# Will this change to a Trainium2 kernel pass its check?

The kernel runs 3 model parts in a row (wan, longf, mobilellm) on the 8 cores of one Trainium2 chip. It is written with Tile and Bass and kept as a source tree under src/, which a build step joins into one file. The check builds it, runs it in the instruction-level simulator with the race detector on, and compares the outputs with a reference. The source before the change passes.

## The change

~~~diff
--- a/src/common/exchange.py
+++ b/src/common/exchange.py
@@ -78,6 +78,17 @@
                 engine.wait_ge(t.line.sent, t.leave)
             engine.clobber_nop([engine.lower_ap(s if _is_ap(s) else s[:]) for s in srcs])
             engine.nop().then_inc(gone, 1)
+    def clear(self, tiles):
+        cleared = self.local("cleared")
+        with self.tc.tile_critical(done={(cleared, 1): tiles}):
+            for t in tiles:
+                last = self.nc.gpsimd.memset(t[:], 0.0)
+            last.then_inc(cleared, 1)
+            self.nc.gpsimd.wait_ge(cleared, 1)
+    def hello(self, arena):
+        dst, src = arena.next("hello"), arena.next("hello")
+        self.nc.gpsimd.memset(src[:], 0.0)
+        return self.swap("hello", dst, src)
     def swap(self, name, dst, src, line=None):
         return self.post(name, lambda r: [Send(r ^ 1, dst[:], src[:])], [dst], [src], line=line)
     def pair_lines(self, n):
--- a/src/common/stream.py
+++ b/src/common/stream.py
@@ -31,10 +31,11 @@
             load.issue(self.tc, slot, self.sems[place])
             self.issued += 1
             self.slots[load.name] = slot
-    def hold(self, net, t):
+    def hold(self, net, *ts):
         here = net.local("held")
         with self.tc.tile_critical(done={(here, 1): []}):
-            self.tc.nc.sync.wait_ge(t.line.recv, t.arrive)
+            for t in ts:
+                self.tc.nc.sync.wait_ge(t.line.recv, t.arrive)
             self.tc.nc.sync.nop().then_inc(here, 1)
     def get(self, name, off=0, parts=128, shape=None):
         while name not in self.slots:
--- a/src/longf/qkv.py
+++ b/src/longf/qkv.py
@@ -4,10 +4,8 @@
 from src.longf.config import KT, OWN, SCALE, T, TILE
 RING = (0, 1, 2, 3)
 def halo_buffers(ctx):
-    a, nc = ctx.arena, ctx.nc
-    ctx.l_k_in, ctx.l_v_in = ([a.next(n) for _ in range(2)] for n in ("l_k_in", "l_v_in"))
-    for t in (*ctx.l_k_in, *ctx.l_v_in):
-        nc.gpsimd.memset(t[:], 0.0)
+    ctx.l_k_in, ctx.l_v_in = ([ctx.arena.next(n) for _ in range(2)] for n in ("l_k_in", "l_v_in"))
+    ctx.net.clear([*ctx.l_k_in, *ctx.l_v_in])
 def _halo(ctx, name, own, dst):
     def table(r):
         g, s = divmod(r, 2)
--- a/src/mobilellm/layer.py
+++ b/src/mobilellm/layer.py
@@ -12,8 +12,7 @@
     yield
 def clear_first(ctx):
     ctx.m_kv_in = [ctx.arena.next("m_kv_in") for _ in range(3)]
-    for t in ctx.m_kv_in:
-        ctx.nc.gpsimd.memset(t[:], 0.0)
+    ctx.net.clear(ctx.m_kv_in)
 def clear_shares(ctx):
     ctx.nc.gpsimd.memset(ctx.arena["m_both"][:], 0.0)
 def send_third(ctx, c):
--- a/src/schedule.py
+++ b/src/schedule.py
@@ -20,6 +20,7 @@
 from src.wan import layer as wan
 from src.wan import output as wan_output
 from src.wan import plan as wan_plan
+from src.wan import start as wan_start
 def run(tc, ins, outs, sbuf, psum):
     nc = tc.nc
     stages = wan_plan.STAGES + longf_plan.STAGES + mobilellm_plan.STAGES
@@ -28,6 +29,7 @@
     ctx.net, ctx.tables = Net(tc), Tables(nc)
     holds = [nc.dram_tensor(f"y{i}_hold", shape, BF16) for i, shape in enumerate(([1024, 1536], [640, 768]))]
     with tc.manual_schedule():
+        wan_start.tokens(ctx)
         ctx.rank = nc.partition_id()
         ctx.stream = Stream(tc, arena, wan_plan.loads(ins, ctx.rank) + longf_plan.loads(ins) + mobilellm_plan.loads(ins), "w_up.4")
         ctx.consts = consts.Consts(ctx)
--- a/src/wan/layer.py
+++ b/src/wan/layer.py
@@ -2,31 +2,24 @@
 from src.wan import attention, cross, ffn, ln1, mod, proj, reduce, source, start
 from src.wan.config import HEADS, T
 from src.wan.proj import TURN
-def begin(ctx, clear_first, fetch_more):
-    a = ctx.arena
+def begin(ctx):
     start.inputs(ctx)
     mod.activate(ctx)
-    clear_first(ctx)
-    ctx.stream.ahead(3)
+    ctx.stream.ahead(2)
+    hello = ctx.net.hello(ctx.arena)
     start.vectors(ctx)
-    ctx.stream.ahead(4)
-    start.source_vectors(ctx)
-    start.memory_rows(ctx)
-    ctx.stream.ahead(3)
-    start.more_vectors(ctx)
-    fetch_more()
     ctx.consts.cast()
     mod.condition(ctx)
-    res = [a.next("x0h") for _ in range(2)]
     for t in range(2):
         ln1.stats(ctx, t)
-    ln1.normalize(ctx, 0)
-    drain(mod.own_part(ctx, ["w_mod_a"]))
-    ln1.normalize(ctx, 1)
+    norm, own = [ln1.normalize(ctx, t) for t in range(2)], mod.own_part(ctx, ["w_mod_a"])
+    play((norm[0], 1), (norm[1], 1), (own, None))
+    ctx.stream.hold(ctx.net, hello, ctx.mod_sent[2])
+    ctx.stream.ahead(3)
+    play((norm[0], None), (norm[1], None))
     start.products(ctx)
     drain(mod.land(ctx, 0, ctx.nc.tensor))
     ln1.modulate(ctx)
-    return res
 def after_keys(ctx, res):
     start.rotary(ctx)
     yield
@@ -35,7 +28,7 @@
         yield
     start.source_products(ctx)
     yield
-def keys(ctx):
+def keys(ctx, fetch_more):
     a, nc, vec = ctx.arena, ctx.nc, ctx.vecs["early"]
     sq, sums = a.next("sq"), []
     def done(j, xg):
@@ -45,6 +38,13 @@
     yield from proj.heads(ctx, "w_k", lambda k: a["hT"][:, :, k, :], lambda i: vec.col("g_kn", i), lambda i: a["bg"][:, 6 + i:7 + i],
                           lambda i: vec.col("b_k", i), sq, done)
     t = proj.post_key_sums(ctx, "kstat", sq, "kstat", "kstat_in")
+    ctx.stream.hold(ctx.net, t)
+    ctx.stream.ahead(2)
+    start.memory_rows(ctx)
+    start.source_vectors(ctx)
+    ctx.stream.ahead(3)
+    start.more_vectors(ctx)
+    fetch_more()
     yield
     rk = a.next("rk")
     proj.key_scale(ctx, "kstat", t, "kstat", "kstat_in", rk)
@@ -53,10 +53,11 @@
         nc.vector.tensor_mul(a["k_own"][:, 2 * j:2 * j + 2, :], sums[j][:], wide)
     ctx.k_sent = ctx.net.gather("k", *ctx.k_in, a["k_own"])
     yield
-def values(ctx):
+def values(ctx, clear_first):
     a = ctx.arena
     yield from proj.values(ctx, "w_v", lambda t, k: a["hT"][:, t, k, :], a["v_own"])
     ctx.v_sent = ctx.net.gather("v", *ctx.v_in, a["v_own"])
+    clear_first(ctx)
     yield
 def queries(ctx):
     a, nc, vec = ctx.arena, ctx.nc, ctx.vecs["early"]
@@ -82,8 +83,9 @@
 def run(ctx, clear_first, fetch_more, prepare, half_done):
     a, net, nc = ctx.arena, ctx.net, ctx.nc
     ctx.k_in, ctx.v_in, ctx.sums = [a.next("k_in") for _ in range(3)], [a.next("v_in") for _ in range(3)], {}
-    res = begin(ctx, clear_first, fetch_more)
-    k, v, small = keys(ctx), values(ctx), after_keys(ctx, res)
+    res = [a.next("x0h") for _ in range(2)]
+    begin(ctx)
+    k, v, small = keys(ctx, fetch_more), values(ctx, clear_first), after_keys(ctx, res)
     play((k, 1), (small, 1), (k, HEADS + 1), (small, 1), (v, 2), (k, None), (v, None), (small, 1), (queries(ctx), None), (small, None))
     ctx.stream.hold(net, ctx.arrivals[-1])
     drain(mod.own_part(ctx, ["w_mod_b.0", "w_mod_b.1"]), source_positions(ctx))
--- a/src/wan/ln1.py
+++ b/src/wan/ln1.py
@@ -5,15 +5,17 @@
 from src.wan.mod import mod
 RING = (4, 5, 6, 7)
 def stats(ctx, t):
-    row_stats(ctx, ctx.arena["mv"][:, t, :], ctx.arena["bn"][:, t], ctx.arena["x_rows"][:, t, :], EPS)
+    row_stats(ctx, ctx.arena["mv"][:, t, :], ctx.arena["bn"][:, t], ctx.arena[f"x_rows{t}"][:], EPS)
 def normalize(ctx, t):
     nc, a = ctx.nc, ctx.arena
-    x, n, mv, nT = a["x_rows"], a["n_rows"], a["mv"], a["nT"]
-    nc.vector.tensor_scalar(n[:, t, :], x[:, t, :], mv[:, t, 0:1], mv[:, t, 1:2], op0=ALU.subtract, op1=ALU.mult)
-    rows_to_cols(ctx, RING, n[:, t], KT, lambda k0, m, ps: nc.vector.tensor_copy(nT[:, t, k0:k0 + m, :], ps[:, :, :]), 6)
+    x, n, mv, nT = a[f"x_rows{t}"], a["n_rows"], a["mv"], a["nT"]
+    nc.vector.tensor_scalar(n[:, t, :], x[:], mv[:, t, 0:1], mv[:, t, 1:2], op0=ALU.subtract, op1=ALU.mult)
+    yield
+    rows_to_cols(ctx, RING, n[:, t], KT, lambda k0, m, ps: (nc.scalar.copy if k0 else nc.vector.tensor_copy)(nT[:, t, k0:k0 + m, :], ps[:, :, :]), 6)
+    yield
 def residual(ctx, t, half_res):
     nc = ctx.nc
-    rows_to_cols(ctx, RING, ctx.arena["x_rows"][:, t], KT, lambda k0, m, ps: nc.scalar.mul(half_res[:, k0:k0 + m, :], ps[:, :, :], 0.5), 6)
+    rows_to_cols(ctx, RING, ctx.arena[f"x_rows{t}"], KT, lambda k0, m, ps: nc.scalar.mul(half_res[:, k0:k0 + m, :], ps[:, :, :], 0.5), 6)
 def modulate(ctx):
     nc, a = ctx.nc, ctx.arena
     nT, h, plus = a["nT"], a["hT"], a["mod_plus"]
--- a/src/wan/plan.py
+++ b/src/wan/plan.py
@@ -16,7 +16,7 @@
         Buf("mod_own", (128, 6), F32, s, "w_att", copies=2), Buf("mod_rows", (6, 128), F32, s, "w_att", copies=2),
         Buf("mods_rows", (48, 128), F32, s, "w_att", copies=2), Buf("mods", (128, 72), F32, s, "w_down"),
         Buf("mod_plus", (128, 2, KT), F32, s, "w_up"), Buf("mod_bias", (128, 3, KT), F32, s, "w_down"),
-        Buf("x_rows", (128, 2, 1536), BF16, s, "w_q"), Buf("n_rows", (128, 2, 1536), BF16, s, "w_mod"),
+        *(Buf(f"x_rows{t}", (128, 1536), BF16, s, "w_q") for t in range(2)), Buf("hello", (1, 8), F32, s, "m_out", copies=2), Buf("n_rows", (128, 2, 1536), BF16, s, "w_mod"),
         Buf("bn", (128, 2, 3, 6), F32, s, s), Buf("mv", (128, 2, 2), F32, s, s),
         Buf("nT", (128, 2, KT, 128), BF16, s, "w_mod"),
         Buf("mem_rows", (128, 2, 1536), BF16, s, "w_mem"), Buf("memT", (128, KT, MEM), BF16, "w_q", "w_mem"),
--- a/src/wan/start.py
+++ b/src/wan/start.py
@@ -3,11 +3,13 @@
 from src.common.vectors import Vectors
 from src.wan.config import KT
 RING = (4, 5, 6, 7)
+def tokens(ctx):
+    for t in range(2):
+        x = ctx.arena[f"x_rows{t}"]
+        fetch(ctx, ctx.nc.sync, f"x{t}", [(x[:], ctx.ins["wan_x"][128 * t:128 * t + 128, :])], [x])
 def inputs(ctx):
     nc, a, ins = ctx.nc, ctx.arena, ctx.ins
     fetch(ctx, nc.scalar, "cond", [(a["cond_rows"][:], ins["wan_cond"].rearrange("o (t p) -> (o t) p", p=128))], [a["cond_rows"]])
-    x = a["x_rows"]
-    fetch(ctx, nc.scalar, "x", [(x[:, t, :], ins["wan_x"][128 * t:128 * t + 128, :]) for t in range(2)], [x])
     ctx.vecs["b_mod"] = Vectors(ctx, "b_", [("b_mod", ins["wan_b_mod"])], nc.scalar)
 def vectors(ctx):
     ctx.vecs["early"] = Vectors(ctx, "e_", [(n, ctx.ins["wan_" + n]) for n in ("b_q", "b_k", "g_qn", "g_kn")], ctx.nc.scalar)
~~~

## Review

The change adds clear and hello, lets hold wait for several transfers, splits x_rows and moves fetches. How do post, wait_ge, line.sent, leave, recv and arrive work, and which engine runs the posts?

~~~text
$ cat -n src/common/exchange.py | sed -n '1,80p'
1	from dataclasses import dataclass
2	from concourse.replica_groups import get_cc_xor_peer_info
3	N_ARMS = 128
4	RANKS = 8
5	@dataclass
6	class Send:
7	    to: int
8	    out: object
9	    src: object
10	    engines: int = 16
11	    def count(self, rank):
12	        return min(self.engines, 16 if (self.to ^ rank) < 4 else 8)
13	@dataclass
14	class Line:
15	    recv: object
16	    sent: object
17	    arrived: int = 0
18	    left: int = 0
19	@dataclass
20	class Transfer:
21	    line: Line
22	    arrive: int
23	    leave: int
24	    dsts: list
25	    srcs: list
26	def _mask(full, n):
27	    bits = [b for b in range(16) if full >> b & 1][:n]
28	    return sum(1 << b for b in bits)
29	class Net:
30	    def __init__(self, tc):
31	        self.tc, self.nc, self.open, self.shared = tc, tc.nc, {}, {}
32	        self.lines, self.turn, self.pairs = 0, 0, [[], []]
33	    def _peer(self, arm, rank, to, n):
34	        p = get_cc_xor_peer_info(arm.logical, rank ^ to, node_id_4=arm.node_id_4)
35	        return dict(pid=p.peer_pid, routing_id=p.peer_routing_id, dma_engine_mask=_mask(p.peer_dma_mask, n))
36	    def local(self, name):
37	        if name not in self.shared:
38	            self.shared[name] = self.tc.alloc_semaphore("net_" + name)
39	        return self.shared[name]
40	    def line(self, name):
41	        self.lines += 1
42	        return Line(*(self.tc.alloc_semaphore(f"{name}{self.lines}_{end}", fresh=True) for end in ("recv", "sent")))
43	    def post(self, name, table, dsts, srcs, after=None, line=None):
44	        nc = self.nc
45	        sends = {r: table(r) for r in range(RANKS)}
46	        arrive = {r: sum(s.count(q) for q in sends for s in sends[q] if s.to == r) for r in range(RANKS)}
47	        leave = {r: sum(s.count(r) for s in sends[r]) for r in range(RANKS)}
48	        line = line or self.line(name)
49	        all_in, all_out = max(arrive.values()), max(leave.values())
50	        line.arrived, line.left = line.arrived + all_in, line.left + all_out
51	        t = Transfer(line, line.arrived, line.left, dsts, srcs)
52	        posted = self.local("posted")
53	        with self.tc.tile_critical(done={(posted, 1): srcs + dsts}):
54	            if after is not None:
55	                nc.gpsimd.wait_ge(after.line.recv, after.arrive)
56	            for arm in nc.gpsimd.switch_core_id(n=N_ARMS):
57	                r = arm.logical % RANKS
58	                for s in sends[r]:
59	                    nc.gpsimd.remote_dma(s.out, s.src, remote_sem=line.recv, local_sem=line.sent, **self._peer(arm, r, s.to, s.count(r)))
60	                for sem, short in ((line.recv, all_in - arrive[r]), (line.sent, all_out - leave[r])):
61	                    if short:
62	                        nc.gpsimd.sem_inc(sem, short)
63	            nc.gpsimd.nop().then_inc(posted, 1)
64	        self.open[name] = t
65	        return t
66	    def land(self, t, engine):
67	        here = self.local(f"here_{engine.engine.name}")
68	        with self.tc.tile_critical(done={(here, 1): t.dsts}):
69	            engine.wait_ge(t.line.recv, t.arrive)
70	            engine.clobber_nop([engine.lower_ap(d if _is_ap(d) else d[:]) for d in t.dsts])
71	            engine.nop().then_inc(here, 1)
72	        t.dsts = []
73	    def retire(self, engine, *names):
74	        ts = [self.open.pop(name) for name in names]
75	        srcs, gone = [s for t in ts for s in t.srcs], self.local(f"gone_{engine.engine.name}")
76	        with self.tc.tile_critical(done={(gone, 1): srcs}):
77	            for t in ts:
78	                engine.wait_ge(t.line.sent, t.leave)
79	            engine.clobber_nop([engine.lower_ap(s if _is_ap(s) else s[:]) for s in srcs])
80	            engine.nop().then_inc(gone, 1)
~~~

Exchange.py 43 to 65 puts remote_dma, the sem_inc calls and the posted nop on gpsimd; land and retire wait on the engine passed in. Hazards named: a second wait_ge(cleared, 1) already met by the first increment; sync held ahead of needed loads; late clears against peer writes; moved bytes. Wan/plan.py is where the change splits x_rows and adds hello. Which stages, buffers and weight loads does the WAN plan list, and in what order?

~~~text
$ cat -n src/wan/plan.py | sed -n '1,80p'
1	from concourse import bass
2	from src.common.arena import Buf
3	from src.common.stream import Load, tall
4	from src.common.types import BF16, F32
5	from src.wan.config import FF_OWN, KT, MEM, T, UP_TILES
6	STAGES = ["w_start", "w_mod", "w_kv", "w_q", "w_mem", "w_att", "w_cross", "w_ln2", "w_up", "w_down", "w_out"]
7	def bufs():
8	    s = "w_start"
9	    return [
10	        Buf("cond_rows", (12, 128), BF16, s, s), Buf("condT", (128, 12), BF16, s, "w_att"),
11	        Buf("b_vrows", (72, 128), BF16, s, s), Buf("b_vcols", (128, 72), F32, s, "w_att"),
12	        Buf("e_vrows", (24, 128), BF16, s, "w_mod"), Buf("e_vcols", (128, 24), F32, s, "w_q"),
13	        Buf("w_vrows", (96, 128), BF16, s, "w_mem"), Buf("w_vcols", (128, 96), F32, s, "w_down"),
14	        Buf("s_vrows", (8, 128), BF16, s, "w_mem"), Buf("s_vcols", (128, 8), F32, s, "w_mem"),
15	        Buf("bg", (128, 12), F32, s, "w_q"), Buf("gg", (128, 2), F32, s, "w_mem"), Buf("bg_source", (128, 2), F32, s, "w_mem"),
16	        Buf("mod_own", (128, 6), F32, s, "w_att", copies=2), Buf("mod_rows", (6, 128), F32, s, "w_att", copies=2),
17	        Buf("mods_rows", (48, 128), F32, s, "w_att", copies=2), Buf("mods", (128, 72), F32, s, "w_down"),
18	        Buf("mod_plus", (128, 2, KT), F32, s, "w_up"), Buf("mod_bias", (128, 3, KT), F32, s, "w_down"),
19	        Buf("x_rows", (128, 2, 1536), BF16, s, "w_q"), Buf("n_rows", (128, 2, 1536), BF16, s, "w_mod"),
20	        Buf("bn", (128, 2, 3, 6), F32, s, s), Buf("mv", (128, 2, 2), F32, s, s),
21	        Buf("nT", (128, 2, KT, 128), BF16, s, "w_mod"),
22	        Buf("mem_rows", (128, 2, 1536), BF16, s, "w_mem"), Buf("memT", (128, KT, MEM), BF16, "w_q", "w_mem"),
23	        Buf("ck_part", (128, 2, MEM), BF16, "w_mem", "w_att"), Buf("cv_part", (128, 2, 192), BF16, "w_mem", "w_att"),
24	        Buf("ck_sq", (128, 2, MEM), BF16, "w_mem", "w_mem"), Buf("ck_sum", (1, MEM), F32, "w_mem", "w_att"), Buf("ck_sums", (8, MEM), F32, s, "w_att"),
25	        Buf("x0h", (128, KT, 128), BF16, s, "w_cross", copies=2), Buf("x2h", (128, 2, KT, 128), BF16, "w_up", "l_in"),
26	        Buf("hT", (128, 2, KT, 128), BF16, "w_mod", "w_q"),
27	        Buf("cs_rows", (128, 2, 2, 64), BF16, s, "w_kv"), Buf("cs_twice", (128, 2, 2, 128), BF16, s, "w_kv"),
28	        Buf("cosT", (128, T), F32, s, "w_q"), Buf("sinT", (128, T), F32, s, "w_q"),
29	        Buf("xg", (128, 2, T), BF16, "w_kv", "w_q", copies=3), Buf("sq", (128, 6, T), BF16, "w_kv", "w_q"),
30	        Buf("t1", (128, 2, T), F32, "w_kv", "w_q", copies=2), Buf("t3", (128, 2, T), F32, "w_kv", "w_kv", copies=3),
31	        Buf("kstat", (128, T), F32, "w_kv", "w_q"), Buf("kstat_in", (128, T), F32, s, "w_kv"),
32	        Buf("rk", (128, T), F32, "w_kv", "w_att", copies=2),
33	        Buf("qstat", (128, 2), F32, s, "w_down"), Buf("qstat_in", (128, 2), F32, s, "w_down"), Buf("rq", (128, 2), F32, s, "w_down"),
34	        Buf("ck", (128, 6, MEM), BF16, s, "w_ln2"), Buf("cv", (128, 2, 768), BF16, s, "w_ln2"),
35	        Buf("k_own", (128, 6, T), BF16, "w_kv", "w_att"), Buf("k_in", (128, 6, T), BF16, s, "w_att", copies=3),
36	        Buf("v_own", (128, 2, 768), BF16, "w_kv", "w_att"), Buf("v_in", (128, 2, 768), BF16, s, "w_att", copies=3),
37	        Buf("qT", (128, 6, T), BF16, "w_q", "w_att"),
38	        Buf("p", (128, 1024), BF16, "w_att", "w_ln2", copies=3),
39	        Buf("pT", (128, 8, 128), BF16, "w_att", "w_ln2", copies=2),
40	        Buf("st", (128, 8), F32, s, "w_down", copies=6),
41	        Buf("mixT", (128, 6, 128), BF16, "w_att", "w_up", copies=2),
42	        Buf("x1", (128, KT, 128), BF16, "w_att", "w_ln2", copies=2), Buf("x2", (128, KT, 128), BF16, "w_cross", "w_up", copies=2),
43	        Buf("part", (128, 4, 128), BF16, "w_att", "l_qkv", copies=6),
44	        Buf("in_o", (128, 4, 128), BF16, "w_q", "w_cross", copies=6),
45	        Buf("in_co", (128, 4, 128), BF16, "w_att", "w_up", copies=6),
46	        Buf("in_down", (128, 4, 128), BF16, "w_ln2", "l_qkv", copies=6),
47	        Buf("cqT", (128, 6, 128), BF16, "w_att", "w_ln2", copies=2), Buf("csq", (128, 6, 128), BF16, "w_att", "w_cross", copies=1),
48	        Buf("cstat", (128, 1), F32, s, "w_down", copies=2), Buf("cstat_in", (128, 1), F32, s, "w_down", copies=2),
49	        Buf("rc", (128, 1), F32, s, "w_down", copies=2),
50	        Buf("mean", (128, 128), F32, "w_ln2", "w_up", copies=2), Buf("rstd", (128, 128), F32, "w_ln2", "w_up", copies=2),
51	        Buf("sq2", (128, KT, 128), BF16, "w_ln2", "w_up"),
52	        Buf("h2T", (128, KT, 128), BF16, "w_ln2", "w_up", copies=2),
53	        Buf("hid", (128, UP_TILES, T), BF16, "w_up", "w_down"),
54	        Buf("x3T", (128, KT, T), BF16, "w_down", "l_qkv"), Buf("x3b", (128, 8, 6, 32), BF16, "w_down", "l_att"),
55	        Buf("y_rows", (128, 2, 1536), BF16, "w_out", "m_out"),
56	    ]
57	def loads(ins, rank):
58	    out = [Load("w_mod_a", ((0, 128, (12, 384)), None, tall(ins["wan_w_mod"], bass.ds(rank * 384, 384))))]
59	    def tall12(w, c, n=384):
60	        out.append(Load(f"{w}.{c}", ((0, 128, (12, n)), None, tall(ins["wan_" + w], slice(384 * c, 384 * c + n)))))
61	    for w in ("w_k", "w_v", "w_q"):
62	        for c in range(2):
63	            tall12(w, c)
64	    for c in range(2):
65	        at = bass.ds(rank * 768 + 3072 + 384 * c, 384)
66	        out.append(Load(f"w_mod_b.{c}", ((0, 128, (12, 384)), None, tall(ins["wan_w_mod"], at))))
67	    out.append(Load("w_ckv", ((0, 128, (12, 192)), None, tall(ins["wan_w_ck"], slice(0, 192))),
68	                    ((12 * 192, 128, (12, 192)), None, tall(ins["wan_w_cv"], slice(0, 192)))))
69	    for w in ("w_o", "w_cq", "w_co"):
70	        for c in range(2):
71	            if w == "w_cq":
72	                tall12(w, c)
73	            else:
74	                out.append(Load(f"{w}.{c}", ((0, 128, (6, 768)), None, tall(ins["wan_" + w], slice(768 * c, 768 * c + 768)))))
75	    for c in range(6):
76	        tall12("w_up", c, min(384, FF_OWN - 384 * c))
77	    down = ins["wan_w_down"]
78	    for c in range(6):
79	        cols = slice(256 * c, 256 * c + 256)
80	        out.append(Load(f"w_down.{c}", ((0, 128, (17, 256)), None, tall(down[0:17 * 128, :], cols)),
~~~

By the plan's order, w_mod_a is loaded before the first hold, w_k.1 and both w_v parts before the second. Now mod_sent[2] in the new hold: what sets it?

~~~text
$ cat -n src/wan/mod.py | sed -n '1,53p'
1	from src.common.matmul import accumulate
2	from src.common.tables import SILU
3	from src.common.types import ACT, ALU, BF16, F32
4	from src.common.exchange import RANKS, Send
5	from src.wan.config import KT
6	RING = (4, 5, 6, 7)
7	def condition(ctx):
8	    nc, a = ctx.nc, ctx.arena
9	    ps = ctx.banks.take(RING, (128, 12), BF16)
10	    nc.tensor.transpose(ps[:], a["cond_rows"][:], ctx.consts.ident[:12, :12])
11	    nc.vector.tensor_copy(a["condT"][:], ps[:])
12	    ctx.vecs["b_mod"].turn(RING)
13	def activate(ctx):
14	    rows = ctx.arena["cond_rows"]
15	    ctx.tables.use(SILU)
16	    ctx.nc.scalar.activation(rows[:], rows[:], ACT.Silu)
17	def own_part(ctx, slots):
18	    nc, a, n = ctx.nc, ctx.arena, 3 * len(slots)
19	    cond, ps, own, rows = a["condT"], ctx.banks.take((0,), (128, n), F32), a.next("mod_own"), a.next("mod_rows")
20	    for c, slot in enumerate(slots):
21	        w = ctx.stream.get(slot, shape=(12, 384))
22	        for j in range(3):
23	            accumulate(nc, ps[:, 3 * c + j:3 * c + j + 1],
24	                       [(w[:, k, 128 * j:128 * j + 128], cond[:, k:k + 1]) for k in range(KT)])
25	    yield
26	    nc.vector.tensor_copy(own[:, 0:n], ps[:])
27	    yield
28	    ps = ctx.banks.take((0,), (n, 128), F32)
29	    nc.tensor.transpose(ps[:], own[:, 0:n], ctx.consts.exact[:])
30	    yield
31	    nc.vector.tensor_copy(rows[0:n], ps[:])
32	    dst = a.next("mods_rows")
33	    ctx.mod_sent = n, dst, ctx.net.post(f"mod{n}", lambda r: [Send(q, dst[n * r:n * r + n, :], rows[0:n], 8) for q in range(RANKS)], [dst], [rows])
34	    yield
35	def land(ctx, at, engine):
36	    nc, a, (n, rows, t) = ctx.nc, ctx.arena, ctx.mod_sent
37	    ctx.net.land(t, engine)
38	    ps = ctx.banks.take((0,), (128, RANKS * n), F32)
39	    nc.tensor.transpose(ps[:], rows[0:RANKS * n], ctx.consts.exact[:RANKS * n, :RANKS * n])
40	    yield
41	    nc.vector.tensor_add(a["mods"][:, at:at + RANKS * n], ps[:], ctx.vecs["b_mod"].col("b_mod", at, RANKS * n))
42	    i = 0 if at == 0 else 1
43	    nc.vector.tensor_scalar(a["mod_plus"][:, i, :], mod(ctx, 3 * i + 1, 0, KT), 1.0, None, op0=ALU.add)
44	    ctx.net.retire(nc.vector, f"mod{n}")
45	    yield
46	def biases(ctx):
47	    nc, a, vec = ctx.nc, ctx.arena, ctx.vecs["wan"]
48	    for i, (k, b) in enumerate(((2, "b_o"), (5, "b_down"))):
49	        nc.vector.scalar_tensor_tensor(a["mod_bias"][:, i, :], mod(ctx, k, 0, KT), 0.5, vec.col(b, 0, KT), op0=ALU.mult, op1=ALU.mult)
50	    nc.vector.tensor_scalar(a["mod_bias"][:, 2, :], vec.col("b_co", 0, KT), 0.5, None, op0=ALU.mult)
51	def mod(ctx, i, k=0, n=1):
52	    a = 12 * i + k
53	    return ctx.arena["mods"][:, a:a + n]
~~~

Mod.py 32 to 33 sets mod_sent from one post on a fresh line and of the stream's loads own_part gets only w_mod_a for it, so the hold does not wait on later loads by those lines. What in schedule.py closes open transfers?

~~~text
$ cat -n src/schedule.py | sed -n '1,50p'
1	from src.common import consts
2	from src.common.arena import Arena, Banks
3	from src.common.context import Ctx
4	from src.common.exchange import Net
5	from src.common.order import chain
6	from src.common.rank0 import store
7	from src.common.stream import Stream, ring_bufs
8	from src.common.tables import Tables
9	from src.common.types import BF16
10	from src.longf import handover as longf_handover
11	from src.longf import layer as longf
12	from src.longf import output as longf_output
13	from src.longf import plan as longf_plan
14	from src.longf import qkv as longf_qkv
15	from src.longf import start as longf_start
16	from src.mobilellm import handover as mobilellm_handover
17	from src.mobilellm import layer as mobilellm
18	from src.mobilellm import plan as mobilellm_plan
19	from src.mobilellm import start as mobilellm_start
20	from src.wan import layer as wan
21	from src.wan import output as wan_output
22	from src.wan import plan as wan_plan
23	def run(tc, ins, outs, sbuf, psum):
24	    nc = tc.nc
25	    stages = wan_plan.STAGES + longf_plan.STAGES + mobilellm_plan.STAGES
26	    arena = Arena(sbuf, [*ring_bufs(stages, "w_cross"), *consts.bufs(stages), *wan_plan.bufs(), *longf_plan.bufs(stages[0]), *mobilellm_plan.bufs(stages[0])], stages)
27	    ctx = Ctx(nc, tc, ins, outs, arena, Banks(psum))
28	    ctx.net, ctx.tables = Net(tc), Tables(nc)
29	    holds = [nc.dram_tensor(f"y{i}_hold", shape, BF16) for i, shape in enumerate(([1024, 1536], [640, 768]))]
30	    with tc.manual_schedule():
31	        ctx.rank = nc.partition_id()
32	        ctx.stream = Stream(tc, arena, wan_plan.loads(ins, ctx.rank) + longf_plan.loads(ins) + mobilellm_plan.loads(ins), "w_up.4")
33	        ctx.consts = consts.Consts(ctx)
34	        handed = []
35	        rest = wan.run(ctx, lambda c: (longf_qkv.halo_buffers(c), mobilellm.clear_first(c)), lambda: (longf_start.fetches(ctx), mobilellm_start.fetches(ctx)),
36	                chain(longf.prepare(ctx), mobilellm.prepare(ctx)), lambda: handed.append(longf_handover.send(ctx)))
37	        mobilellm.clear_shares(ctx)
38	        longf.run(ctx, handed[0], chain(rest, wan_output.rows(ctx)), lambda: handed.append(mobilellm_handover.send_columns(ctx)))
39	        longf_output.rows(ctx)
40	        rows = mobilellm_handover.send_rows(ctx)
41	        h = mobilellm_handover.columns(ctx, handed[1])
42	        held = wan_output.send(ctx, holds[0]), longf_output.send(ctx, holds[1])
43	        def stores():
44	            ctx.stream.ahead(99)
45	            for i, t in enumerate(held):
46	                ctx.net.land(t, nc.sync)
47	                store(ctx, outs[i][:, :], holds[i][:, :])
48	        mobilellm.run(ctx, h, rows, stores)
49	        mobilellm.store_rows(ctx)
50	    ctx.net.retire(nc.sync, *list(ctx.net.open))
~~~

Schedule.py 50 retires every open transfer on sync, hello included, and 35 passes two clears into wan.run, so both clears share one local semaphore cleared. Does a page in docs describe done, waits inside a body, and a semaphore used in several bodies?

~~~text
$ grep -rnE 'done=|tile_critical|cumulative|same semaphore|wait_ge' docs
(library or docs, not printed)
~~~

The search pointed to docs/trainium-docs/programming-models/02-tile.md lines 118 to 162: in a section with done, values count from entry and sections may share a semaphore. How does the page count the values of a listed semaphore in a section with done=?

~~~text
$ cat -n docs/trainium-docs/programming-models/02-tile.md | sed -n '80,159p'
(library or docs, not printed)
~~~

02-tile.md 147 and 157 say that in a section with done= the values count from its entry: until the context closes, Tile keeps the total of a listed semaphore and raises the body's own wait_ge calls on it by what it had reached when the section began. So the wait of a second clear is not met by the increment of the first. The late clear is next: which lines place, clear, send into and read m_kv_in, l_k_in, l_v_in and the buffers of x_rows?

~~~text
$ grep -rnE 'm_kv_in|l_k_in|l_v_in|x_rows|halo_buffers|clear_first|clear_shares|m_both|_halo\(|send_third' src
src/wan/layer.py:5:def begin(ctx, clear_first, fetch_more):
src/wan/layer.py:9:    clear_first(ctx)
src/wan/layer.py:82:def run(ctx, clear_first, fetch_more, prepare, half_done):
src/wan/layer.py:85:    res = begin(ctx, clear_first, fetch_more)
src/wan/start.py:9:    x = a["x_rows"]
src/wan/plan.py:19:        Buf("x_rows", (128, 2, 1536), BF16, s, "w_q"), Buf("n_rows", (128, 2, 1536), BF16, s, "w_mod"),
src/wan/ln1.py:8:    row_stats(ctx, ctx.arena["mv"][:, t, :], ctx.arena["bn"][:, t], ctx.arena["x_rows"][:, t, :], EPS)
src/wan/ln1.py:11:    x, n, mv, nT = a["x_rows"], a["n_rows"], a["mv"], a["nT"]
src/wan/ln1.py:16:    rows_to_cols(ctx, RING, ctx.arena["x_rows"][:, t], KT, lambda k0, m, ps: nc.scalar.mul(half_res[:, k0:k0 + m, :], ps[:, :, :], 0.5), 6)
src/mobilellm/layer.py:13:def clear_first(ctx):
src/mobilellm/layer.py:14:    ctx.m_kv_in = [ctx.arena.next("m_kv_in") for _ in range(3)]
src/mobilellm/layer.py:15:    for t in ctx.m_kv_in:
src/mobilellm/layer.py:17:def clear_shares(ctx):
src/mobilellm/layer.py:18:    ctx.nc.gpsimd.memset(ctx.arena["m_both"][:], 0.0)
src/mobilellm/layer.py:19:def send_third(ctx, c):
src/mobilellm/layer.py:28:    both = ctx.arena["m_both"]
src/mobilellm/layer.py:34:    nc, both, out = ctx.nc, ctx.arena["m_both"], ctx.outs[2].rearrange("(g p) d -> p g d", p=128)
src/mobilellm/layer.py:47:    drain(attention.attend(ctx, [a["m_kv"], *ctx.m_kv_in]))
src/mobilellm/layer.py:54:    drain(sublayer.hidden(ctx, ctx.m_h2), sublayer.down(ctx, a["m_x1"], lambda c: send_third(ctx, c), lambda share: send_share(ctx, share)))
src/mobilellm/plan.py:18:        Buf("m_kv", (128, KV_WIDTH), BF16, "w_up", "m_att"), Buf("m_kv_in", (128, KV_WIDTH), BF16, start, "m_att", copies=3),
src/mobilellm/plan.py:27:        Buf("m_y", (128, D), BF16, "m_down", "m_out"), Buf("m_hold", (128, 4, 384), BF16, "m_qkv", "m_out", copies=2), Buf("m_both", (128, 2, 4, 384), BF16, "w_out", "m_out"),
src/mobilellm/qkv.py:45:        return [Send(2 * to + s, ctx.m_kv_in[(to ^ g) - 1][:], kv[:]) for to in (3, 2, 1) if to > g]
src/mobilellm/qkv.py:46:    ctx.m_sent = ctx.net.post("m_kv", table, list(ctx.m_kv_in), [kv])
src/schedule.py:35:        rest = wan.run(ctx, lambda c: (longf_qkv.halo_buffers(c), mobilellm.clear_first(c)), lambda: (longf_start.fetches(ctx), mobilellm_start.fetches(ctx)),
src/schedule.py:37:        mobilellm.clear_shares(ctx)
src/longf/plan.py:13:        Buf("l_k_in", (128, 3, T), BF16, start, "l_att", copies=2), Buf("l_v_in", (TILE, 2, 384), BF16, start, "l_att", copies=2),
src/longf/attention.py:9:    q, k, v, mask, k_in, v_in = a["l_q"], a["l_k"], a["l_v"], a["l_mask"], ctx.l_k_in, ctx.l_v_in
src/longf/qkv.py:6:def halo_buffers(ctx):
src/longf/qkv.py:8:    ctx.l_k_in, ctx.l_v_in = ([a.next(n) for _ in range(2)] for n in ("l_k_in", "l_v_in"))
src/longf/qkv.py:9:    for t in (*ctx.l_k_in, *ctx.l_v_in):
src/longf/qkv.py:11:def _halo(ctx, name, own, dst):
src/longf/qkv.py:33:    ctx.halo_k = _halo(ctx, "l_k", k, ctx.l_k_in)
src/longf/qkv.py:38:    ctx.halo_v = _halo(ctx, "l_v", v, ctx.l_v_in)
~~~

Plans give m_kv_in, l_k_in and l_v_in the stage start, and longf/qkv.py 33, 38 and mobilellm/qkv.py 45 to 46 send into them. What comes between the new clear in values and those sends in wan.run, and where is prepare played?

~~~text
$ cat -n src/wan/layer.py | sed -n '71,124p'
71	def source_positions(ctx):
72	    yield from start.memory(ctx)
73	    yield from source.project(ctx)
74	    ctx.source_sent = source.send(ctx)
75	def before_out(ctx):
76	    yield from mod.land(ctx, 24, ctx.nc.tensor)
77	    mod.biases(ctx)
78	    yield
79	    yield from source.finish(ctx, ctx.source_sent)
80	    ctx.net.retire(ctx.nc.vector, "source")
81	    yield
82	def run(ctx, clear_first, fetch_more, prepare, half_done):
83	    a, net, nc = ctx.arena, ctx.net, ctx.nc
84	    ctx.k_in, ctx.v_in, ctx.sums = [a.next("k_in") for _ in range(3)], [a.next("v_in") for _ in range(3)], {}
85	    res = begin(ctx, clear_first, fetch_more)
86	    k, v, small = keys(ctx), values(ctx), after_keys(ctx, res)
87	    play((k, 1), (small, 1), (k, HEADS + 1), (small, 1), (v, 2), (k, None), (v, None), (small, 1), (queries(ctx), None), (small, None))
88	    ctx.stream.hold(net, ctx.arrivals[-1])
89	    drain(mod.own_part(ctx, ["w_mod_b.0", "w_mod_b.1"]), source_positions(ctx))
90	    ctx.vecs["wan"].turn(TURN)
91	    proj.query_scale(ctx, "q", ctx.q_sums, a["qstat"], a["qstat_in"], a["rq"])
92	    pieces = before_out(ctx)
93	    for t in ctx.arrivals[:3]:
94	        net.land(t, nc.tensor)
95	    k_tiles = [a["k_own"], *ctx.k_in]
96	    v_rows = [v[:, t, :] for v in (a["v_own"], *ctx.v_in) for t in range(2)]
97	    mix, xb, cq, stat, stat_in, rc = ([a.next(n) for _ in range(2)] for n in ("mixT", "x1", "cqT", "cstat", "cstat_in", "rc"))
98	    look = attention.attend(ctx, k_tiles, v_rows, mix)
99	    out = [reduce.attention_out(ctx, t, "w_o", mix[t], xb[t], "in_o", half_res=res[t], scale=2, bias_row=0) for t in range(2)]
100	    query = [cross.queries(ctx, t, xb[t], cq[t], stat[t], stat_in[t]) for t in range(2)]
101	    play((look, 3))
102	    for t in ctx.arrivals[3:]:
103	        net.land(t, nc.tensor)
104	    play((look, 1), (pieces, 1), (look, 1), (pieces, 1), (look, 1), (pieces, 1), (look, 3), (pieces, 1), (look, 1), (pieces, None), (out[0], 1), (look, 1), (out[0], 1), (look, 1), (out[0], 1), (look, 1), (out[0], 1), (look, 1),
105	         (out[0], 1), (look, 1), (out[0], 1), (look, None), (out[0], 1), (query[0], 1))
106	    net.retire(nc.tensor, "k_near", "k_far", "k_hop", "v_near", "v_far", "v_hop")
107	    mix2, xb2 = [a.next("mixT") for _ in range(2)], [a.next("x2") for _ in range(2)]
108	    seek = [cross.attend(ctx, t, cq[t], stat[t], stat_in[t], rc[t], mix2[t]) for t in range(2)]
109	    out2 = [reduce.attention_out(ctx, t, "w_co", mix2[t], xb2[t], "in_co", res=xb[t], bias_row=2) for t in range(2)]
110	    h2 = [a.next("h2T") for _ in range(2)]
111	    norm = [ffn.norm(ctx, xb2[t], h2[t]) for t in range(2)]
112	    play((query[0], 1), (out[1], 1), (query[0], 2), (out[1], 1), (query[0], 1), (out[1], 1), (seek[0], 1), (out[1], 1), (seek[0], 3),
113	         (out[1], 1), (seek[0], 1), (out[1], 1), (seek[0], 1), (out[1], 1), (query[1], 1), (seek[0], 1), (query[1], 2), (seek[0], None),
114	         (out2[0], 1), (query[1], 1), (out2[0], 1), (query[1], 1), (out2[0], 1), (seek[1], 1), (out2[0], 1),
115	         (seek[1], 3), (out2[0], 1), (seek[1], 1), (out2[0], 1), (seek[1], 1), (out2[0], 1), (norm[0], 1), (seek[1], 1), (norm[0], 1),
116	         (seek[1], None), (out2[1], 1), (norm[0], 2), (out2[1], 1), (norm[0], 1), (out2[1], 1), (norm[0], 1), (out2[1], 1),
117	         (norm[0], 1))
118	    up = [ffn.up(ctx, t, h2[t]) for t in range(2)]
119	    play((up[0], 1), (out2[1], 2), (up[0], 1), (out2[1], 1), (norm[1], 1), (up[0], 1), (norm[1], 3),
120	         (up[0], 1), (norm[1], None), (up[0], None), (up[1], 1), (ffn.halve(ctx, 0, xb2[0]), None), (prepare, 1),
121	         (up[1], 1), (ffn.halve(ctx, 1, xb2[1]), None), (prepare, None), (up[1], None))
122	    down = ffn.down(ctx, half_done)
123	    play((down, 6))
124	    return down
~~~

Layer.py 87 to 89 plays keys, values and queries, then own_part for mod b, whose all-to-all post follows the clear; prepare plays at 120 to 121, after before_out lands it on tensor at 76. The line steps of keys and the order of the kstat hold remain. How many yields does proj.heads have, and what feeds kstat?

~~~text
$ cat -n src/wan/proj.py | sed -n '1,67p'
1	from src.common.matmul import accumulate, parts
2	from src.common.norms import column_sums, rsqrt
3	from src.common.types import ACT, F32
4	from src.wan.config import D, EPS, HEADS, KT, SCALE, T
5	ACC, TURN = (0, 1, 2, 3), (4, 5, 6, 7)
6	def heads(ctx, weight, src, gain, bias_gain, bias, sq, done):
7	    nc, late = ctx.nc, None
8	    for i in range(HEADS):
9	        w = ctx.stream.get(f"{weight}.{i // 3}", shape=(12, 384))
10	        at = 128 * (i % 3)
11	        ps = ctx.banks.take(ACC, (128, T), F32)
12	        pieces = len(src(0).shape) - 1
13	        accumulate(nc, ps[:] if pieces == 1 else parts(ps[:], 2), [(w[:, k, at:at + 128], src(k)) for k in range(KT)])
14	        if i % 2 == 0:
15	            xg = ctx.arena.next("xg")
16	        nc.scalar.activation(xg[:, i % 2, :], ps[:], ACT.Identity, bias=bias_gain(i), scale=gain(i))
17	        nc.scalar.activation(sq[:, i, :], ps[:], ACT.Square, bias=bias(i))
18	        if late is not None:
19	            done(*late)
20	        late = (i // 2, xg) if i % 2 else None
21	        yield
22	    done(*late)
23	    yield
24	def rope(ctx, xg, emit):
25	    nc, a = ctx.nc, ctx.arena
26	    cos, sin = (a[n][:].unsqueeze(1).broadcast_to([128, 2, T]) for n in ("cosT", "sinT"))
27	    t1, t2 = a.next("t1"), a.next("t1")
28	    nc.vector.tensor_mul(t1[:], xg[:], cos)
29	    ps = ctx.banks.take(TURN, (128, 2, T), F32)
30	    for j in range(2):
31	        nc.tensor.matmul(ps[:, j, :], ctx.consts.turn[:], xg[:, j, :], start=True, stop=True)
32	    nc.vector.tensor_mul(t2[:], ps[:], sin)
33	    emit(t1, t2)
34	def post_key_sums(ctx, name, sq, stat, stat_in):
35	    nc, a = ctx.nc, ctx.arena
36	    ps = ctx.banks.take(ACC, (128, T), F32)
37	    column_sums(ctx, ps[:], [sq[:, i, :] for i in range(HEADS)])
38	    nc.scalar.copy(a[stat][:], ps[:])
39	    return ctx.net.swap(name, a[stat_in], a[stat])
40	def key_scale(ctx, name, t, stat, stat_in, out):
41	    nc, a = ctx.nc, ctx.arena
42	    ctx.net.land(t, nc.vector)
43	    nc.vector.tensor_add(out[:], a[stat][:], a[stat_in][:])
44	    ctx.net.retire(nc.vector, name)
45	    rsqrt(ctx, out[:], out[:], D, EPS)
46	def row_sums(ctx, ring, name, sq, stat, stat_in, tokens):
47	    nc = ctx.nc
48	    ps = ctx.banks.take(ring, (128, len(tokens)), F32)
49	    for j, tok in enumerate(tokens):
50	        accumulate(nc, ps[:, j:j + 1], [(sq[:, i, tok], ctx.consts.ones[:, 0:1]) for i in range(HEADS)])
51	    nc.vector.tensor_copy(stat[:], ps[:])
52	    return ctx.net.swap(name, stat_in, stat)
53	def query_scale(ctx, name, t, stat, stat_in, out):
54	    nc = ctx.nc
55	    ctx.net.land(t, nc.vector)
56	    nc.vector.tensor_add(out[:], stat[:], stat_in[:])
57	    ctx.net.retire(nc.vector, name)
58	    rsqrt(ctx, out[:], out[:], D, EPS, factor=SCALE)
59	def values(ctx, weight, src, out):
60	    nc = ctx.nc
61	    for c in range(2):
62	        w = ctx.stream.get(f"{weight}.{c}", shape=(12, 384))
63	        for t in range(2):
64	            ps = ctx.banks.take(ACC, (128, 384), F32)
65	            accumulate(nc, ps[:], [(src(t, k), w[:, k, :]) for k in range(KT)])
66	            nc.scalar.copy(out[:, t, 384 * c:384 * c + 384], ps[:])
67	            yield
~~~

Proj.py 6 to 23 gives HEADS plus one yields, so the step at (k, HEADS + 1) reaches post_key_sums, whose swap at 39 precedes the new hold. For the late clear, what computes kv in MobileLLM and on which engine before the m_kv post?

~~~text
$ cat -n src/mobilellm/qkv.py | sed -n '8,60p'
8	    cos, sin = (a["m_cs"][:, i, :].unsqueeze(1) for i in range(2))
9	    x = ps.rearrange("p (h e) -> p h e", e=HD)
10	    t1, t2, out = (a[n][:, at:at + heads, :] for n in ("m_t1", "m_t2", "m_qk"))
11	    half = lambda v, i: v[:, :, 32 * i:32 * i + 32]
12	    wide = lambda v: v.broadcast_to([T, heads, 32])
13	    for i in range(2):
14	        nc.vector.tensor_mul(half(t1, i), half(x, i), wide(cos))
15	        nc.vector.tensor_mul(half(t2, i), half(x, 1 - i), wide(sin))
16	    nc.vector.tensor_sub(half(out, 0), half(t1, 0), half(t2, 0))
17	    nc.vector.tensor_add(half(out, 1), half(t1, 1), half(t2, 1))
18	def _flip(ctx, tiles):
19	    rows = ctx.arena["m_qk"][:].rearrange("p h e -> p (h e)")
20	    ps = ctx.banks.take(TR, (128, len(tiles), T), BF16)
21	    for n, j in enumerate(tiles):
22	        ctx.nc.tensor.transpose(ps[:, n, :], rows[:, 128 * j:128 * j + 128], ctx.consts.ident[:])
23	    return ps
24	def project(ctx, h):
25	    nc, a = ctx.nc, ctx.arena
26	    kv, q = a["m_kv"], a["m_q"]
27	    wb = ctx.stream.get("m_qkv", shape=(9, 448))
28	    ps_b = ctx.banks.take(ACC, (T, 448), F32)
29	    accumulate(nc, ps_b[:], [(h[:, k, :], wb[:, k, :]) for k in range(KT)])
30	    yield
31	    wa = ctx.stream.get("m_q", shape=(9, 512))
32	    ps_a = ctx.banks.take(ACC, (T, 512), F32)
33	    accumulate(nc, ps_a[:], [(h[:, k, :], wa[:, k, :]) for k in range(KT)])
34	    nc.scalar.copy(kv[:, 2 * T:], ps_b[:, 256:448])
35	    _turn(ctx, ps_b[:, 0:256], 4, 8)
36	    yield
37	    last = _flip(ctx, (4, 5))
38	    yield
39	    for i in range(KV):
40	        j, b = divmod(HEADS + i, 2)
41	        at = slice(64 * (i % 2), 64 * (i % 2) + 64)
42	        (nc.scalar.copy if i == 1 else nc.vector.tensor_copy)(kv[at, T * (i // 2):T * (i // 2) + T], last[64 * b:64 * b + 64, j - 4, :])
43	    def table(r):
44	        g, s = divmod(r, 2)
45	        return [Send(2 * to + s, ctx.m_kv_in[(to ^ g) - 1][:], kv[:]) for to in (3, 2, 1) if to > g]
46	    ctx.m_sent = ctx.net.post("m_kv", table, list(ctx.m_kv_in), [kv])
47	    yield
48	    _turn(ctx, ps_a[:], 8, 0)
49	    yield
50	    ps = _flip(ctx, (0, 1, 2, 3))
51	    yield
52	    for i in range(HEADS):
53	        j, b = divmod(i, 2)
54	        to = 64 * ((i // RATIO) % 2)
55	        src = ps[64 * b:64 * b + 64, j, :] if j < 4 else last[0:64, 0, :]
56	        if i % 2:
57	            nc.scalar.mul(q[to:to + 64, i, :], src, SCALE)
58	        else:
59	            nc.vector.tensor_scalar(q[to:to + 64, i, :], src, SCALE, None, op0=ALU.mult)
60	    yield
~~~

MobileLLM qkv.py 29 to 46 feeds kv from tensor matmuls and posts afterwards, so m_kv follows the mod b landing on tensor if project is traced later. The halos are open: what fills longf's own k and v before _halo, and where is it called?

~~~text
$ cat -n src/longf/qkv.py | sed -n '1,44p'
1	from src.common.exchange import Send
2	from src.common.matmul import accumulate
3	from src.common.types import ACT, ALU, F32
4	from src.longf.config import KT, OWN, SCALE, T, TILE
5	RING = (0, 1, 2, 3)
6	def halo_buffers(ctx):
7	    a, nc = ctx.arena, ctx.nc
8	    ctx.l_k_in, ctx.l_v_in = ([a.next(n) for _ in range(2)] for n in ("l_k_in", "l_v_in"))
9	    for t in (*ctx.l_k_in, *ctx.l_v_in):
10	        nc.gpsimd.memset(t[:], 0.0)
11	def _halo(ctx, name, own, dst):
12	    def table(r):
13	        g, s = divmod(r, 2)
14	        return ([Send(2 * g + 2 + s, dst[0][:], own[:], 8)] if g < 3 else []) + ([Send(2 * g - 2 + s, dst[1][:], own[:], 8)] if g else [])
15	    return ctx.net.post(name, table, list(dst), [own])
16	def project(ctx):
17	    nc, a, vec = ctx.nc, ctx.arena, ctx.vecs["longf"]
18	    x, q, k, v = a["l_x"], a["l_q"], a["l_k"], a["l_v"]
19	    wq, wk = (ctx.stream.get("l_qk", off, shape=(6, 384)) for off in (0, 2304))
20	    wv = ctx.stream.get("l_vo", shape=(6, 384))
21	    def columns(w):
22	        ps = ctx.banks.take(RING, (128, 3, T), F32)
23	        for i in range(3):
24	            accumulate(nc, ps[:, i, :], [(w[:, c, 128 * i:128 * i + 128], x[:, c, :]) for c in range(KT)])
25	        return ps
26	    ps = columns(wk)
27	    yield
28	    rows = [ctx.banks.take(RING, (TILE, OWN), F32) for _ in range(2)]
29	    for t in range(2):
30	        accumulate(nc, rows[t][:], [(x[:, c, TILE * t:TILE * t + TILE], wv[:, c, :]) for c in range(KT)])
31	    for i in range(3):
32	        nc.scalar.activation(k[:, i, :], ps[:, i, :], ACT.Identity, bias=vec.col("b_k", i))
33	    ctx.halo_k = _halo(ctx, "l_k", k, ctx.l_k_in)
34	    yield
35	    ps = columns(wq)
36	    for t in range(2):
37	        nc.scalar.copy(v[:, t, :], rows[t][:])
38	    ctx.halo_v = _halo(ctx, "l_v", v, ctx.l_v_in)
39	    yield
40	    for b in range(2):
41	        half = slice(64 * b, 64 * b + 64)
42	        for i in range(3):
43	            nc.vector.tensor_scalar(q[half, 2 * i + b, :], ps[half, i, :], vec.col("b_q", i)[half], SCALE, op0=ALU.add, op1=ALU.mult)
44	    yield
~~~

Longf qkv.py 24 to 38 fills k and v from tensor matmuls before the halo posts, which leaves the point of the call open. Where are both project functions played relative to prepare and wan.run?

~~~text
$ grep -rnE 'project\(|def prepare|def run\(' src
src/wan/layer.py:73:    yield from source.project(ctx)
src/wan/layer.py:82:def run(ctx, clear_first, fetch_more, prepare, half_done):
src/wan/source.py:8:def project(ctx):
src/mobilellm/layer.py:6:def prepare(ctx):
src/mobilellm/layer.py:41:def run(ctx, h, rows_sent, stores):
src/mobilellm/layer.py:44:    drain(qkv.project(ctx, h))
src/mobilellm/qkv.py:24:def project(ctx, h):
src/schedule.py:23:def run(tc, ins, outs, sbuf, psum):
src/longf/layer.py:4:def prepare(ctx):
src/longf/layer.py:10:def run(ctx, sent, beside, ready):
src/longf/layer.py:16:    project = qkv.project(ctx)
src/longf/qkv.py:16:def project(ctx):
~~~

Longf layer.py 16 and MobileLLM layer.py 44 call project inside their run functions, which schedule.py 38 and 48 place after wan.run. Count, hold and clear hazards are closed by read lines; SBUF placement and the hello split stay open. Does the changed kernel pass?

## Verdict

1. The change puts part of the stream's loads behind two new holds, splits x_rows, adds hello, and clears the receive buffers after the v gather.
2. Count: both clears share cleared. By 02-tile.md 147 and 157, in a section with done= the values of a listed semaphore count from the section's entry, so the second wait is not met by the first increment. Closed.
3. Sync holds: the hello swap, the mod post (mod.py 33) and the kstat swap (proj.py 39) are traced before their holds. w_mod_a is loaded before the first, w_k.1 and both w_v parts before the second. Closed.
4. Late clear: gpsimd waits for cleared before its later mod b post (layer.py 89), an all-to-all landed on tensor at layer.py 76. Peers compute k, v and kv from matmuls on tensor (longf/qkv.py 24 to 38, mobilellm/qkv.py 29 to 46), in runs after wan.run, and post them after that. The memsets therefore precede the peers' writes. Closed.
5. Open: the new SBUF placement (64 bytes more for hello, x_rows in halves) was not computed, and the split of hello's 32 bytes over 16 engines stays open. Both weigh less than the closed orders, so the kernel likely passes.

Forecast: passes.

## The check

~~~text
tile_stack_wan_longf_mobilellm.py: 49 modules, 1961 lines
Relative error of output 0 in the simulator: 4.532e-03
Relative error of output 1 in the simulator: 6.809e-03
Relative error of output 2 in the simulator: 7.194e-03
1 passed
~~~

## What the pass rests on

The changed kernel passed, with output errors of 4.532e-03, 6.809e-03 and 7.194e-03. The candidate guard is the wait for cleared at the end of clear. How does lib/concourse/race_detector.pyi describe same-engine order, completion and remote DMA?

~~~text
$ grep -rnE 'order|complet|happens|program|sequencer|engine|pipeline' lib/concourse/race_detector.pyi
(library or docs, not printed)
~~~

Race_detector.pyi line 74 says a remote DMA carries an engine's clock, but those lines do not say whether issued and unfinished compute is in it. What do the docs say of the race detector, Pool sequencer order and work still in the pipeline?

~~~text
$ grep -rnE 'race detector|Race detector|in-order|in order.{0,80}(Pool|GpSimd|sequencer)|sequencer instruction|dispatched' docs
(library or docs, not printed)
~~~

The search pointed to docs/trainium-docs/engines/04-gpsimd-engine.md line 145, on raw Pool sequences: the simulator's race detector reports a Pool instruction that, without a wait, reads partitions that a different Q7 core wrote in the preceding one. Which later Pool instruction can leave before an earlier memset is complete, according to the lines around it?

~~~text
$ cat -n docs/trainium-docs/engines/04-gpsimd-engine.md | sed -n '118,150p'
(library or docs, not printed)
~~~

Lines 133 to 145, on raw Bass, say that a wait on a Pool instruction's semaphore is held until that instruction completes, while each Q7 core goes on to the following Pool instruction once its own share is done, but a later Pool wait elsewhere could likely also prove the clear. The order of clear before peers' m_kv sends looks stronger. What stands around project in MobileLLM's run?

~~~text
$ cat -n src/mobilellm/layer.py | sed -n '1,53p'
1	from src.common.exchange import Send
2	from src.common.order import drain, play
3	from src.common.rank0 import store
4	from src.mobilellm import attention, qkv, start, sublayer
5	from src.mobilellm.sublayer import WIDTH
6	def prepare(ctx):
7	    ctx.vecs["mobilellm"].turn((4, 5, 6, 7))
8	    start.mask(ctx)
9	    yield
10	    ctx.nc.gpsimd.memset(ctx.arena["m_q"][:], 0.0)
11	    ctx.nc.gpsimd.memset(ctx.arena["m_kv"][:], 0.0)
12	    yield
13	def clear_first(ctx):
14	    ctx.m_kv_in = [ctx.arena.next("m_kv_in") for _ in range(3)]
15	    ctx.net.clear(ctx.m_kv_in)
16	def clear_shares(ctx):
17	    ctx.nc.gpsimd.memset(ctx.arena["m_both"][:], 0.0)
18	def send_third(ctx, c):
19	    y, hold = ctx.arena["m_y"], ctx.arena.next("m_hold")
20	    ctx.m_holds.append(hold)
21	    def table(r):
22	        g, s = divmod(r, 2)
23	        half, at = slice(192 * s, 192 * s + 192), WIDTH * c + 192 * s
24	        return [Send(0, hold[:, g, half], y[:, at:at + 192], 8)]
25	    ctx.m_rows_sent.append(ctx.net.post(f"y2{c}", table, [hold], [y]))
26	def send_share(ctx, share):
27	    both = ctx.arena["m_both"]
28	    def table(r):
29	        g, s = divmod(r, 2)
30	        return [Send(0, both[:, s, g, :], share[:], 8)]
31	    ctx.m_share_sent = ctx.net.post("y2share", table, [both], [share])
32	def store_rows(ctx):
33	    nc, both, out = ctx.nc, ctx.arena["m_both"], ctx.outs[2].rearrange("(g p) d -> p g d", p=128)
34	    ctx.net.land(ctx.m_share_sent, nc.vector)
35	    nc.vector.tensor_add(both[:, 0], both[:, 0], both[:, 1])
36	    for c, (t, hold) in enumerate(zip(ctx.m_rows_sent, ctx.m_holds)):
37	        ctx.net.land(t, ctx.nc.sync)
38	        store(ctx, out[:, :, WIDTH * c:WIDTH * c + WIDTH], hold[:])
39	    store(ctx, out[:, :, 2 * WIDTH:], both[:, 0])
40	def run(ctx, h, rows_sent, stores):
41	    a, net, nc = ctx.arena, ctx.net, ctx.nc
42	    ctx.m_rows_sent, ctx.m_holds = [], []
43	    drain(qkv.project(ctx, h))
44	    net.land(ctx.m_sent, nc.tensor)
45	    net.retire(nc.tensor, "m_in", "m_rows")
46	    drain(attention.attend(ctx, [a["m_kv"], *ctx.m_kv_in]))
47	    net.retire(nc.tensor, "m_kv")
48	    net.land(rows_sent, nc.vector)
49	    out = sublayer.attention_out(ctx, a["m_mix"])
50	    play((out, 4))
51	    stores()
52	    drain(out, sublayer.norm(ctx, a["m_x1"]))
53	    drain(sublayer.hidden(ctx, ctx.m_h2), sublayer.down(ctx, a["m_x1"], lambda c: send_third(ctx, c), lambda share: send_share(ctx, share)))
~~~

Lines 13 to 15 clear m_kv_in early, and 43 projects and posts m_kv, with no clear in run. Is the order of that clear before the all-to-all mod b post what protects m_kv_in from peers' sends? The patch moves the clear to the start of run and changes nothing else.

The clear of m_kv_in stands on gpsimd after the v gather and before the mod b all-to-all post, which every peer lands on tensor before it computes the kv that it sends (qkv.py 29 to 46). That order tells a sending peer that the receiver's memsets are over. With the clear at the start of MobileLLM's run, after the earlier hand-over posts, nothing read leads from a receiver's memset to a sender's m_kv post. A remote write into m_kv_in should meet an unordered gpsimd memset, and the race detector should report it.

~~~diff
--- a/src/mobilellm/layer.py
+++ b/src/mobilellm/layer.py
@@ -12,7 +12,6 @@
     yield
 def clear_first(ctx):
     ctx.m_kv_in = [ctx.arena.next("m_kv_in") for _ in range(3)]
-    ctx.net.clear(ctx.m_kv_in)
 def clear_shares(ctx):
     ctx.nc.gpsimd.memset(ctx.arena["m_both"][:], 0.0)
 def send_third(ctx, c):
@@ -40,6 +39,7 @@
 def run(ctx, h, rows_sent, stores):
     a, net, nc = ctx.arena, ctx.net, ctx.nc
     ctx.m_rows_sent, ctx.m_holds = [], []
+    net.clear(ctx.m_kv_in)
     drain(qkv.project(ctx, h))
     net.land(ctx.m_sent, nc.tensor)
     net.retire(nc.tensor, "m_in", "m_rows")
~~~

The build should succeed and the run should fail with RaceCondition between a gpsimd memset of an m_kv_in tile and a peer's remote DMA for m_kv into the same bytes.

~~~text
tile_stack_wan_longf_mobilellm.py: 49 modules, 1961 lines
E   concourse.bass_interp.WorkerRaceCondition: Worker process crashed during simulation: 4 (exit code 1), 6 (exit code 1), 7 (exit code 1), 8 (exit code 1)
E   Worker 4 raised bass_rust.RaceCondition: Multi-core race on m_kv_in_0_3432: prior op issued by core 3, current op issued by core 1 (detected on core 3)
E   WRITE(m_kv_in_0_3432) without proper synchronization with prior op WRITE(m_kv_in_0_3432) which is core 3 Pool instruction #39, but this WRITE is only synchronized with core 3 Pool instructions through #38.
E   Prior Instruction I-22739 :  PL Memset out=[dt.bfloat16@m_kv_in_0_3432_set:[[448, 128], [1, 448]]] mode=Const constant=0  layer=timed_kernel
E   Current Instruction I-22815 :  PL RemoteDMAHostgenTriggerAnt out=[dt.bfloat16@m_kv_in_0_3432_set:[[448, 128], [1, 448]]] in=[dt.bfloat16@m_kv_0_15086_set:[[448, 128], [1, 448]]] local_sem_update=SyncUpdate(sync_type='semaphore', id=200, ant_name='m_kv31_sent', update_mode='sem-add-imm', update_value=16, update_reg=None) dma_engine_masks=[65535] alu_ops=[0] n_srcs=[1] n_dsts=[1] dst_core_ids=[7] dst_routing_ids=[0] dst_write_sems=[199] dst_write_sem_names=['m_kv31_recv'] src_core_ids=[256] src_read_sems=[256] src_read_sem_names=['']  layer=timed_kernel
E   Prior WRITE AP: PhysicalAccessPattern(ap=[[448, 128], [1, 448]], offset=0, dtype=dt.bfloat16, dynamic_ap_info=None, memref='m_kv_in_0_3432', memsetref='m_kv_in_0_3432_set', shape_register=None, bass_ap=None)
E   Current WRITE AP: PhysicalAccessPattern(ap=[[448, 128], [1, 448]], offset=0, dtype=dt.bfloat16, dynamic_ap_info=None, memref='m_kv_in_0_3432', memsetref='m_kv_in_0_3432_set', shape_register=None, bass_ap=None)
E   Shadow view of prior WRITE:2060
E   Shadow view of current WRITE:2060
E   Prior Instruction Traceback:
E     File "test_sim_stack_wan_longf_mobilellm.py", line 1161, in test_tile_stack_wan_longf_mobilellm
E       _rtest()
E     File "test_sim_stack_wan_longf_mobilellm.py", line 867, in test_tile_stack_wan_longf_mobilellm
E       _ret = tile_stack_wan_longf_mobilellm_kernel(tc, ins, outs)
E     File "src/main.py:11, in tile_stack_wan_longf_mobilellm_kernel
E       schedule__run(tc, ins, outs, sbuf, psum)
E     File "src/schedule.py:50, in schedule__run
E       mobilellm_layer__run(ctx, h, rows, stores)
E     File "src/mobilellm/layer.py:42, in mobilellm_layer__run
E       net.clear(ctx.m_kv_in)
E     File "src/common/exchange.py:85, in clear
E       last = self.nc.gpsimd.memset(t[:], 0.0)
E   Current Instruction Traceback:
E     File "test_sim_stack_wan_longf_mobilellm.py", line 1161, in test_tile_stack_wan_longf_mobilellm
E       _rtest()
E     File "test_sim_stack_wan_longf_mobilellm.py", line 867, in test_tile_stack_wan_longf_mobilellm
E       _ret = tile_stack_wan_longf_mobilellm_kernel(tc, ins, outs)
E     File "src/main.py:11, in tile_stack_wan_longf_mobilellm_kernel
E       schedule__run(tc, ins, outs, sbuf, psum)
E     File "src/schedule.py:50, in schedule__run
E       mobilellm_layer__run(ctx, h, rows, stores)
E     File "src/mobilellm/layer.py:43, in mobilellm_layer__run
E       common_order__drain(mobilellm_qkv__project(ctx, h))
E     File "src/common/order.py:3, in common_order__drain
E       for _ in s:
E     File "src/mobilellm/qkv.py:46, in mobilellm_qkv__project
E       ctx.m_sent = ctx.net.post("m_kv", table, list(ctx.m_kv_in), [kv])
E     File "src/common/exchange.py:59, in post
E       nc.gpsimd.remote_dma(s.out, s.src, remote_sem=line.recv, local_sem=line.sent, **self._peer(arm, r, s.to, s.count(r)))
E   (The other workers' errors are in this exception's `raised`, and on stderr.)
1 failed
~~~

## Why

The changed kernel passed with clear_first called in values (src/wan/layer.py), ahead of the mod b all-to-all post, which before_out lands on tensor before project in src/mobilellm/qkv.py runs the matmuls that feed kv for the m_kv post. Moving only the clear of m_kv_in to just before that project left no post between it and m_kv's, and gave RaceCondition: core 1's remote write into m_kv_in_0_3432 was synchronized with core 3's Pool instructions only through #38, while the memset was #39. The runs do not isolate mod b from other posts that may carry this order, nor do they remove the wait on cleared or vary the halo tiles, hello or the sync holds. In these runs, clearing m_kv_in in the WAN part held, and clearing it just before project in MobileLLM's run raced with a peer's send.

Read before the verdict: src/common/exchange.py:1-80, src/wan/plan.py:1-80, src/wan/mod.py:1-53, src/schedule.py:1-50, docs/trainium-docs/programming-models/02-tile.md:80-159, src/wan/layer.py:71-124, src/wan/proj.py:1-67, src/mobilellm/qkv.py:8-60, src/longf/qkv.py:1-44.
